# Will this change to a Trainium2 kernel pass its check?

The kernel runs 3 model parts in a row (tinystar, lstm, stablelm) on the 8 cores of one Trainium2 chip. It is written with Tile and Bass and kept as a source tree under src/, which a build step joins into one file. The check builds it, runs it in the instruction-level simulator with the race detector on, and compares the outputs with a reference. The source before the change passes.

## The change

~~~diff
--- a/src/loads.py
+++ b/src/loads.py
@@ -15,9 +15,9 @@
         Gate("kv0"), o0, *up0[:2], *keys[0:2], *up0[2:], down0[0], keys[2], down0[1], kv1, keys[3], down0[2], keys[4],
         down0[3], q1, keys[5], o1, keys[6], *up1[:2],
         Gate("kv1"), *keys[7:9], *up1[2:], *keys[9:11], *down1[:2], keys[11], down1[2], *keys[12:16], down1[3],
-        w_in, w_back, lstm_o, so, sq,
-        Gate("xt"), sk,
-        Gate("state0"), sv,
-        Gate("state1"), *values,
+        w_in, w_back, lstm_o,
+        Gate("xt"), sq,
+        Gate("state0"), sk,
+        Gate("state1"), sv, so, *values,
     ]
 
--- a/src/lstm/state.py
+++ b/src/lstm/state.py
@@ -4,10 +4,10 @@
 def load_state(core, ins):
     arena, nc = core.arena, core.nc
     h0 = arena.tile("h0", [SEQS, WIDTH], BF16, name="h0")
-    nc.sync.dma_start(out=h0[:], in_=ins["lstm_h0"][:, :].rearrange("(j c) n -> c j n", c=8))
+    nc.gpsimd.dma_start(out=h0[:], in_=ins["lstm_h0"][:, :].rearrange("(j c) n -> c j n", c=8))
     c0 = arena.tile("c0", [SEQS, P], BF16, name="c0")
     mine = ins["lstm_c0"][:, :].rearrange("(j c) (b u) -> b c j u", c=8, u=P)[bass.ds(core.pid, 1)].squeeze(0)
-    nc.sync.dma_start(out=c0[:], in_=mine)
+    nc.gpsimd.dma_start(out=c0[:], in_=mine)
     return h0, c0
 def turn_state(core, h0, c0):
     arena, nc, eye = core.arena, core.nc, core.consts.eye
--- a/src/schedule.py
+++ b/src/schedule.py
@@ -28,9 +28,9 @@
         core.consts.load("step", "spread", "split")
         late = []
         def load_rest():
-            core.stable_gains = Columns(core, "stable_gains", 8, stablelm_weights.column_vectors(ins), core.nc.sync)
+            core.stable_gains = Columns(core, "stable_gains", 8, stablelm_weights.column_vectors(ins), core.nc.gpsimd)
             rows = lstm_weights.row_vectors(ins, core.pid) + stablelm_weights.row_vectors(ins)
-            core.rows_late = Rows(core, "rows_late", rows, core.nc.sync)
+            core.rows_late = Rows(core, "rows_late", rows, core.nc.gpsimd)
             late.extend([lstm_state.load_state(core, ins), stablelm_weights.load_angles(core, ins)])
         keys = Keys(core, "turn_keys")
         x, (xt, handover_exchange) = tinystar.run(core, x, load_rest, keys.turn_groups)
@@ -43,9 +43,10 @@
         sent = []
         def between(t, rows):
             if t == 2:
-                sent.append(handover.send_output(core, y0))
                 core.spare.add(stablelm.task(core, keys, angles, rows[0], rows[1], outs[2]))
             core.spare.fill(BUDGET[t])
+            if t == 2:
+                sent.append(handover.send_output(core, y0))
             if t == 4:
                 handover.store_output(core, sent[0], outs[0])
         lstm.run(core, loaded, xt, outs[1], between)
--- a/src/stablelm/weights.py
+++ b/src/stablelm/weights.py
@@ -15,7 +15,7 @@
 def load_angles(core, ins):
     raw = core.arena.tile("angles", [P, 2, ROTARY], BF16, name="angles_raw")
     for i, name in enumerate(("cos", "sin")):
-        core.nc.sync.dma_start(out=raw[:, i, :], in_=ins[f"stablelm_{name}"][:, :].to_broadcast([P, ROTARY]))
+        core.nc.gpsimd.dma_start(out=raw[:, i, :], in_=ins[f"stablelm_{name}"][:, :].to_broadcast([P, ROTARY]))
     return raw
 def cast_angles(core, raw):
     out = core.arena.tile("angles_cast", [P, 2, ROTARY], F32, name="angles")
--- a/src/tinystar/handover.py
+++ b/src/tinystar/handover.py
@@ -27,10 +27,10 @@
     marks = exchange.send(parts, "R p f -> S p R f")
     core.stream.open("xt", marks[1])
 def send_output(core, y0):
-    rows = core.arena.tile("outputs", [P, 8, WIDTH], BF16, name="y0_all")
-    send_to_first(core, rows[:], lambda rank: rows[:, rank, :], y0[:])
+    rows = core.nc.dram_tensor("y0_first", [8 * P, WIDTH], BF16)
+    slots = rows[:, :].rearrange("(m c) d -> c m d", c=8)
+    send_to_first(core, rows[:, :], lambda rank: slots[rank], y0[:])
     return rows
 def store_output(core, rows, out):
-    target = out[:, :].rearrange("(m c) d -> m (c d)", c=8)
-    store_on_first(core, core.nc.sync, target, rows[:].rearrange("m c d -> m (c d)"))
+    store_on_first(core, core.nc.sync, out[:, :], rows[:, :])
 
~~~

## Review

The diff moves weights sq, sk, sv and so to later gates in src/loads.py, moves DMAs to gpsimd, and turns the tile y0_all into a DRAM tensor, so send_output no longer takes the arena spot "outputs". Starting from these diff names: where else do send_to_first, store_on_first, the tag "outputs" and the weights so, sq, sk, sv appear?

~~~text
$ grep -rnE 'send_to_first|store_on_first|"outputs"|\bso\b|\bsq\b|\bsk\b|\bsv\b|y0_all|load_rest|Gate\(|plan' src
src/tinystar/handover.py:1:from src.common.exchange import Gather, send_to_first, store_on_first
src/tinystar/handover.py:30:    rows = core.arena.tile("outputs", [P, 8, WIDTH], BF16, name="y0_all")
src/tinystar/handover.py:31:    send_to_first(core, rows[:], lambda rank: rows[:, rank, :], y0[:])
src/tinystar/handover.py:35:    store_on_first(core, core.nc.sync, target, rows[:].rearrange("m c d -> m (c d)"))
src/tinystar/layer.py:25:def run(core, x, load_rest, turn_keys):
src/tinystar/layer.py:42:            load_rest()
src/schedule.py:30:        def load_rest():
src/schedule.py:36:        x, (xt, handover_exchange) = tinystar.run(core, x, load_rest, keys.turn_groups)
src/common/arena.py:1:from src.common.plan import BANKS, BANK_BYTES, SPOTS
src/common/stream.py:2:from src.common.plan import SLOT, SLOTS
src/common/plan.py:58:    ("outputs", 12288),
src/common/plan.py:70:LATE_WEIGHTS = {"sk": 0, "sv": 8192, "w_in": 36864, "w_back": 45056, "lstm_o": 53248, "so": 55296, "sq": 63488}
src/common/plan.py:78:    ("sq", 512),
src/common/plan.py:93:        return "ring", 4096 * group if group < 4 else LATE_WEIGHTS["sq"] + 4096 * (group - 4)
src/common/exchange.py:30:def send_to_first(core, out, slot, mine):
src/common/exchange.py:41:def store_on_first(core, engine, out, source):
src/lstm/output.py:2:from src.common.exchange import Gather, send_to_first, store_on_first
src/lstm/output.py:42:    send_to_first(core, rows[:, :], lambda rank: slots[rank], mine)
src/lstm/output.py:43:    store_on_first(core, core.nc.sync, out[SEQS * first : SEQS * (first + n), :], rows[:, :])
src/lstm/weights.py:2:from src.common.plan import LATE_WEIGHTS
src/build.py:4:The walk starts at src/main.py. In the joined file each module's top-level names get the module's path as a prefix, so two
src/loads.py:10:    sq, sk, sv, so = stablelm.loads(ins)
src/loads.py:15:        Gate("kv0"), o0, *up0[:2], *keys[0:2], *up0[2:], down0[0], keys[2], down0[1], kv1, keys[3], down0[2], keys[4],
src/loads.py:17:        Gate("kv1"), *keys[7:9], *up1[2:], *keys[9:11], *down1[:2], keys[11], down1[2], *keys[12:16], down1[3],
src/loads.py:18:        w_in, w_back, lstm_o, so, sq,
src/loads.py:19:        Gate("xt"), sk,
src/loads.py:20:        Gate("state0"), sv,
src/loads.py:21:        Gate("state1"), *values,
src/stablelm/output.py:2:from src.common.exchange import Gather, send_to_first, store_on_first
src/stablelm/output.py:15:    w = core.stream.get("so")
src/stablelm/output.py:21:    send_to_first(core, rows[:], lambda rank: rows[:, rank, :], mine[:])
src/stablelm/output.py:22:    store_on_first(core, nc.sync, out[:, :], rows[:].rearrange("b r f -> b (r f)"))
src/stablelm/project.py:66:    q = arena.tile("sq", [P, MINE], BF16, name="sq")
src/stablelm/weights.py:1:from src.common.plan import LATE_WEIGHTS
src/stablelm/weights.py:10:    return out + [Load("so", [P, KT, MINE], [(whole, o)], "ring", LATE_WEIGHTS["so"])]
src/stablelm/cache.py:1:from src.common.plan import values_spot
~~~

The grep showed "outputs" placed at src/common/plan.py:58, LATE_WEIGHTS at line 70 giving sq offset 63488, and line 93 placing something at LATE_WEIGHTS["sq"] as well; send_to_first is at src/common/exchange.py:30. Which names share bytes of the ring with sq, sk, sv and so, and which spot or order do "outputs" and the others have in plan.py?

~~~text
$ cat -n src/common/plan.py | sed -n '44,110p'
44	    ("rows", 9728),
45	    ("wkv", 1536),
46	])
47	_share("const_raw", "hid")
48	_share("kv", "mixed")
49	_share("x_first", "mix")
50	_share("gains_rows", "x")
51	_share("y0t", "hid")
52	_late = _lay(_work, [
53	    ("xt", 9216),
54	    ("x_mine", 1536),
55	    ("step", 3456),
56	    ("y1_mine", 2048),
57	    ("y1", 4096),
58	    ("outputs", 12288),
59	    ("sx", 2048),
60	    ("query_blocks", 2048),
61	    ("v_new", 512),
62	    ("scores", 2048),
63	    ("top", 256),
64	    ("spread_max", 512),
65	])
66	_share("y0", "sx")
67	_share("x_raw", "query_blocks")
68	_share("y2_mine", "v_new")
69	_share("smix", "spread_max")
70	LATE_WEIGHTS = {"sk": 0, "sv": 8192, "w_in": 36864, "w_back": 45056, "lstm_o": 53248, "so": 55296, "sq": 63488}
71	_gap = _ring + 16384
72	_lay(_gap, [
73	    ("sxn", 2048),
74	    ("sh", 4096),
75	    ("qk", 2048),
76	    ("turning", 1024),
77	    ("product", 1024),
78	    ("sq", 512),
79	    ("angles_cast", 64),
80	], _gap + 20480)
81	_lay(_gap, [
82	    ("shifted", 2048),
83	    ("weight_blocks", 4096),
84	    ("new_diagonal", 1024),
85	    ("srec", 2048),
86	    ("smix_half", 2048),
87	    ("sx_mine", 512),
88	    ("smix_all", 4096),
89	    ("y2", 4096),
90	], _gap + 20480)
91	def values_spot(group):
92	    if group < 6:
93	        return "ring", 4096 * group if group < 4 else LATE_WEIGHTS["sq"] + 4096 * (group - 4)
94	    return "keys", 4096 * (group - 6)
95	BANKS = {
96	    "wide": (0, 2, 2),
97	    "queries": (0, 1, 2),
98	    "turn_keys": (2, 1, 2),
99	    "narrow": (4, 1, 2),
100	    "total": (6, 1, 2),
101	    "up": (4, 1, 4),
102	    "gates": (0, 1, 4),
103	    "rows": (4, 1, 1),
104	    "late": (5, 1, 2),
105	    "qkv": (5, 2, 1),
106	    "odd": (7, 1, 1),
107	}
~~~

plan.py puts value groups 0 to 3 at ring bytes 0 to 16384, over sk (0) and sv (8192), and groups 4 and 5 from 63488, over sq. From core.stream in the diff and src/common/stream.py in the grep: how does the stream order loads, gates, places and reuse of ring bytes, and what does get do?

~~~text
$ cat -n src/common/stream.py | sed -n '1,80p'
1	from src.common.order import SYNC
2	from src.common.plan import SLOT, SLOTS
3	from src.common.types import BF16
4	SEMAPHORES = 12
5	RUN, SHORT_RUN = 1536, 256
6	class Load:
7	    def __init__(self, name, shape, parts, spot=None, at=0, run=RUN):
8	        self.name, self.shape, self.parts, self.spot, self.at, self.run = name, shape, parts, spot, at, run
9	class Gate:
10	    def __init__(self, name):
11	        self.name = name
12	class Stream:
13	    def __init__(self, core, items):
14	        self.core, self.items, self.next, self.slot, self.count = core, list(items), 0, 0, 0
15	        self.landed = [core.tc.alloc_semaphore(f"landed{i}") for i in range(SEMAPHORES)]
16	        self.tiles, self.marks, self.gate = {}, {}, None
17	    def open(self, name, mark):
18	        self.marks[name] = mark
19	    def start(self, name):
20	        while name not in self.tiles:
21	            self._step()
22	    def run_ahead(self, count):
23	        for _ in range(count):
24	            if self.next == len(self.items) or (isinstance(self.items[self.next], Gate) and self.items[self.next].name not in self.marks):
25	                return
26	            self._step()
27	    def get(self, name, ahead=4):
28	        self.start(name)
29	        self.run_ahead(ahead)
30	        return self.tiles[name]
31	    def _step(self):
32	        item, core = self.items[self.next], self.core
33	        self.next += 1
34	        if isinstance(item, Gate):
35	            self.gate = self.marks[item.name]
36	            return
37	        if item.spot is None:
38	            spot, at = "ring", self.slot % SLOTS * SLOT
39	            self.slot += 1
40	        else:
41	            spot, at = item.spot, item.at
42	        tile = core.arena.tile(spot, item.shape, BF16, at=at, name=f"w_{item.name}")
43	        landed = self.landed[self.count % SEMAPHORES]
44	        self.count += 1
45	        done = {(landed, 16 * len(item.parts)): [tile[:]]}
46	        with core.tc.tile_critical(name=f"load_{item.name}", done=done) as section:
47	            for pick, source in item.parts:
48	                core.nc.sync.dma_start(out=pick(tile), in_=source, max_dma_last_dim=item.run).then_inc(landed, 16)
49	        if self.gate is not None:
50	            core.tc.add_manual_dep(section, self.gate.ins.name, SYNC, reason="bulk loads wait for the exchange")
51	        self.tiles[item.name] = tile
52	def whole(tile):
53	    return tile[:]
~~~

stream.py showed that Stream loads in list order on nc.sync, rotates 12 landed semaphores, adds a manual dependency on self.gate, and looks up self.marks at lines 23 to 35. From its open, start, run_ahead and get: which code opens the marks state0, state1 and xt, and in which order are sq, sk, sv, so and the values fetched?

~~~text
$ grep -rnE 'stream\.|stream_|spare|values_spot|LATE_WEIGHTS|state\{|"state|Load\(' src
src/tinystar/handover.py:28:    core.stream.open("xt", marks[1])
src/tinystar/layer.py:41:            core.stream.start("up01")
src/tinystar/project.py:19:    w = core.stream.get(f"kv{i}")
src/tinystar/project.py:28:    core.stream.open(f"kv{i}", mark)
src/tinystar/project.py:31:    w = core.stream.get(f"q{i}")
src/tinystar/weights.py:9:    kv = Load(f"kv{i}", [P, KT, 2 * HEAD], [
src/tinystar/weights.py:13:    q = Load(f"q{i}", [P, KT, WIDTH], [(whole, spread(w["q"]))])
src/tinystar/weights.py:14:    o = Load(f"o{i}", [P, KT, WIDTH], [(whole, w["o"].rearrange("(k p) n -> p k n", p=P))])
src/tinystar/weights.py:18:        ups.append(Load(f"up{i}{j}", [P, KT, WIDTH], [(whole, spread(w["up"][:, cut]))]))
src/tinystar/weights.py:19:        downs.append(Load(f"down{i}{j}", [P, KT, WIDTH], [(whole, spread(w["down"][cut, :]))]))
src/tinystar/residual.py:12:    w = core.stream.get(f"o{i}")
src/tinystar/residual.py:15:def feed_forward(core, i, x, h, spare, times):
src/tinystar/residual.py:21:            w = core.stream.get(f"up{i}{j // KT}")
src/tinystar/residual.py:25:            spare()
src/tinystar/residual.py:29:    weights = [core.stream.get(f"down{i}{j}") for j in range(HIDDEN // WIDTH)]
src/schedule.py:22:        core.stream.start("q0")
src/schedule.py:42:        core.spare.add(keys.task())
src/schedule.py:47:                core.spare.add(stablelm.task(core, keys, angles, rows[0], rows[1], outs[2]))
src/schedule.py:48:            core.spare.fill(BUDGET[t])
src/schedule.py:52:        core.spare.finish()
src/common/core.py:10:        self.spare = Background()
src/common/plan.py:23:    ("state", 3072),
src/common/plan.py:25:    ("state_mine", 384),
src/common/plan.py:70:LATE_WEIGHTS = {"sk": 0, "sv": 8192, "w_in": 36864, "w_back": 45056, "lstm_o": 53248, "so": 55296, "sq": 63488}
src/common/plan.py:91:def values_spot(group):
src/common/plan.py:93:        return "ring", 4096 * group if group < 4 else LATE_WEIGHTS["sq"] + 4096 * (group - 4)
src/lstm/step.py:41:        mine = core.arena.tile("state_mine", [P, SEQS], BF16, at=192 * (t % 2), name=f"mine{t}")
src/lstm/step.py:49:        self.tile = core.arena.tile("state", [P, KT, SEQS], BF16, at=1536 * ((t + 1) % 2), name=f"state{t + 1}")
src/lstm/step.py:50:        self.exchange = Gather(core, [self.tile[:]], "state")
src/lstm/step.py:53:        self.core.stream.open(f"state{self.t}", mark)
src/lstm/output.py:34:    core.stream.open(f"rows{t}", mark)
src/lstm/layer.py:10:    w_in, w_back, w_o = stream.get("w_in"), stream.get("w_back"), stream.get("lstm_o")
src/lstm/state.py:14:    state = arena.tile("state", [P, KT, SEQS], BF16, at=0, name="state0")
src/lstm/weights.py:2:from src.common.plan import LATE_WEIGHTS
src/lstm/weights.py:11:    at = LATE_WEIGHTS
src/lstm/weights.py:13:        Load("w_in", [P, KT, 4, P], gate_blocks(ins["lstm_w_in"], pid), "ring", at["w_in"]),
src/lstm/weights.py:14:        Load("w_back", [P, KT, 4, P], gate_blocks(ins["lstm_w_back"], pid), "ring", at["w_back"]),
src/lstm/weights.py:15:        Load("lstm_o", [P, KT, P], [(whole, ins["lstm_w_o"][:, :].rearrange("(k p) n -> p k n", p=P))], "ring", at["lstm_o"]),
src/loads.py:20:        Gate("state0"), sv,
src/loads.py:21:        Gate("state1"), *values,
(50 lines in all)
~~~

The grep showed state marks opened at src/lstm/step.py:53 and row marks at src/lstm/output.py:34; its cap hid the stablelm getters. From src/stablelm/project.py:66 in the first grep, whose tag "sq" is also laid out in the gap: in what order does the projection get sq, sk and sv, and what is read from where?

~~~text
$ cat -n src/stablelm/project.py | sed -n '1,76p'
1	from src.common.matmul import accumulate
2	from src.common.norm import normalize
3	from src.common.types import ACT, ALU, BF16, F32, P, X
4	from src.stablelm.config import BLOCKS, EPS, HEAD, HEADS, MINE, ROTARY, SEQS, UNIQUE
5	def take_rows(core, first, second):
6	    x = core.arena.tile("sx", [P, UNIQUE], BF16, name="sx")
7	    core.nc.gpsimd.tensor_copy(x[0:96, :], first[:].rearrange("s r u -> s (r u)"))
8	    core.nc.vector.tensor_copy(x[96:P, :], second[0:32, :, :].rearrange("s r u -> s (r u)"))
9	    return x
10	def normed(core, x):
11	    arena, nc = core.arena, core.nc
12	    xn = arena.tile("sxn", [P, UNIQUE], BF16, name="sxn")
13	    normalize(core, xn[:], x[:], UNIQUE, EPS, "s", chunk=512)
14	    h = arena.tile("sh", [P, 2, BLOCKS, SEQS], BF16, name="sh")
15	    view = xn[:].rearrange("t (p k) -> t k p", k=BLOCKS)
16	    banks = [arena.bank("late", [P, BLOCKS // 2, SEQS], BF16, turn=j, name=f"sh_bank{j}") for j in range(2)]
17	    for k in range(BLOCKS):
18	        nc.tensor.transpose(banks[k // 4][:, k % 4, :], view[:, k, :], core.consts.eye[:])
19	    for k in range(BLOCKS // 2):
20	        for a in range(2):
21	            for j in (k, k + 4):
22	                source, out = banks[j // 4][:, j % 4, :], h[:, a, j, :]
23	                gain, bias = core.stable_gains.at("g", a, j), core.stable_gains.at("b", a, j)
24	                if j < 4:
25	                    nc.vector.tensor_scalar(out, source, gain, bias, ALU.mult, ALU.add)
26	                else:
27	                    nc.scalar.activation(out, source, ACT.Identity, bias=bias, scale=gain)
28	    return h
29	def queries_keys_values(core, h):
30	    bank = core.arena.bank("qkv", [P, 3, MINE], F32, name="sqkv_bank")
31	    ones = core.consts.ones[0:1, 0:SEQS]
32	    for i, name in enumerate(("q", "k", "v")):
33	        w = core.stream.get(f"s{name}")
34	        pairs = [(h[:, a, k, :], w[:, BLOCKS * a + k, :]) for a in range(2) for k in range(BLOCKS)]
35	        accumulate(core.nc, bank[:, i, :], pairs + [(ones, core.rows_late.at(f"s_b_{name}", 0, MINE))])
36	        yield 2.1
37	    return bank
38	def rotated(core, bank, angles):
39	    arena, nc = core.arena, core.nc
40	    qk = arena.tile("qk", [P, 2 * HEADS, HEAD], F32, name="qk")
41	    source = bank[:, 0:2, :].rearrange("b i (h e) -> b (i h) e", e=HEAD)
42	    nc.scalar.copy(qk[:, :, 2 * ROTARY :], source[:, :, 2 * ROTARY :])
43	    shape = [P, 2 * HEADS, ROTARY]
44	    cos, sin = (angles[:, i, :].unsqueeze(1).to_broadcast(shape) for i in range(2))
45	    lo, hi = source[:, :, 0:ROTARY], source[:, :, ROTARY : 2 * ROTARY]
46	    part = lambda i: arena.tile("turning", shape, F32, at=256 * i, name=f"turning{i}")
47	    a, b, c, d = (part(i) for i in range(4))
48	    nc.vector.tensor_tensor(a[:], lo, cos, ALU.mult)
49	    nc.vector.tensor_tensor(b[:], hi, sin, ALU.mult)
50	    nc.vector.tensor_tensor(c[:], hi, cos, ALU.mult)
51	    nc.vector.tensor_tensor(d[:], lo, sin, ALU.mult)
52	    nc.vector.tensor_tensor(qk[:, :, 0:ROTARY], a[:], b[:], ALU.subtract)
53	    nc.vector.tensor_tensor(qk[:, :, ROTARY : 2 * ROTARY], c[:], d[:], ALU.add)
54	    return qk
55	def new_scores(core, qk):
56	    arena, nc = core.arena, core.nc
57	    product = arena.tile("product", [P, HEADS, HEAD], F32, name="product")
58	    nc.vector.tensor_tensor(product[:], qk[:, 0:HEADS, :], qk[:, HEADS:, :], ALU.mult)
59	    out = arena.tile("small", [P, HEADS], F32, at=384, name="new_scores")
60	    nc.vector.tensor_reduce(out[:], product[:], X, ALU.add)
61	    return out
62	def turned_queries(core, qk):
63	    arena, nc = core.arena, core.nc
64	    out = arena.tile("query_blocks", [P, SEQS, 2, 2, 2], BF16, name="query_blocks")
65	    nc.gpsimd.memset(out[:], 0.0)
66	    q = arena.tile("sq", [P, MINE], BF16, name="sq")
67	    nc.vector.tensor_copy(q[:].rearrange("b (h e) -> b h e", e=HEAD), qk[:, 0:HEADS, :])
68	    bank = arena.bank("odd", [P, 2, SEQS], BF16, name="sq_bank")
69	    for i in range(2):
70	        nc.tensor.transpose(bank[:, i, :], q[:, i * P : (i + 1) * P], core.consts.eye[:])
71	    for half in range(2):
72	        for par in range(2):
73	            target = out[half * HEAD : (half + 1) * HEAD, :, half, :, par].rearrange("e b i -> e i b")
74	            source = bank[par * HEAD : (par + 1) * HEAD, :, :]
75	            (nc.vector.tensor_copy if par else nc.scalar.copy)(target, source)
76	    return out
~~~

The stream items and their gates depend on when the loop calls between and when the state marks open. In what order does src/schedule.py allocate, send, store, fill and run the background task around its hunk in the diff?

~~~text
$ cat -n src/schedule.py | sed -n '1,56p'
1	from contextlib import ExitStack
2	from src.common.core import Core
3	from src.common.stream import Stream
4	from src.common.vectors import Columns, Rows
5	from src.loads import bulk
6	from src.lstm import layer as lstm
7	from src.lstm import state as lstm_state
8	from src.lstm import weights as lstm_weights
9	from src.stablelm import layer as stablelm
10	from src.stablelm import weights as stablelm_weights
11	from src.stablelm.cache import Keys
12	from src.tinystar import handover
13	from src.tinystar import layer as tinystar
14	from src.tinystar import weights as tinystar_weights
15	BUDGET = (2.3, 1.2, 5, 6, 6, 6, 6, 6)
16	def run(tc, ins, outs):
17	    with ExitStack() as stack:
18	        core = Core(stack, tc)
19	        stack.enter_context(tc.manual_schedule())
20	        x = tinystar.load_tokens(core, ins)
21	        core.stream = Stream(core, bulk(core, ins))
22	        core.stream.start("q0")
23	        core.load_consts()
24	        core.consts.load("eye")
25	        core.gains = Columns(core, "gains", 6, tinystar_weights.column_vectors(ins), core.nc.scalar)
26	        core.consts.cast("eye")
27	        core.rows = Rows(core, "rows", tinystar_weights.row_vectors(ins), core.nc.scalar)
28	        core.consts.load("step", "spread", "split")
29	        late = []
30	        def load_rest():
31	            core.stable_gains = Columns(core, "stable_gains", 8, stablelm_weights.column_vectors(ins), core.nc.sync)
32	            rows = lstm_weights.row_vectors(ins, core.pid) + stablelm_weights.row_vectors(ins)
33	            core.rows_late = Rows(core, "rows_late", rows, core.nc.sync)
34	            late.extend([lstm_state.load_state(core, ins), stablelm_weights.load_angles(core, ins)])
35	        keys = Keys(core, "turn_keys")
36	        x, (xt, handover_exchange) = tinystar.run(core, x, load_rest, keys.turn_groups)
37	        loaded, angles = late
38	        y0 = handover.round_output(core, x)
39	        handover.send_input(core, y0, handover_exchange)
40	        keys.role = "late"
41	        keys.turn_groups(1)
42	        core.spare.add(keys.task())
43	        sent = []
44	        def between(t, rows):
45	            if t == 2:
46	                sent.append(handover.send_output(core, y0))
47	                core.spare.add(stablelm.task(core, keys, angles, rows[0], rows[1], outs[2]))
48	            core.spare.fill(BUDGET[t])
49	            if t == 4:
50	                handover.store_output(core, sent[0], outs[0])
51	        lstm.run(core, loaded, xt, outs[1], between)
52	        core.spare.finish()
~~~

In src/schedule.py the change puts spare.fill(BUDGET[2]), with budget 5, ahead of send_output, which reads y0; plan.py line 66 shares y0 with sx, which take_rows places at src/stablelm/project.py:6 and writes at lines 7 and 8. From that: which lines call take_rows and yield costs, and how does the Background of src/common/core.py:10 spend a budget?

~~~text
$ grep -rnE 'take_rows|yield|class Background|def (fill|finish|add|task|turn_groups)\b|budget|next\(|spent|"y0"|BATCH|GROUPS' src
src/tinystar/handover.py:7:    y0 = core.arena.tile("y0", [P, WIDTH], BF16, name="y0")
src/common/plan.py:66:_share("y0", "sx")
src/common/tasks.py:1:class Background:
src/common/tasks.py:4:    def add(self, task):
src/common/tasks.py:6:    def fill(self, budget):
src/common/tasks.py:7:        while budget > 0 and self.tasks:
src/common/tasks.py:8:            cost = next(self.tasks[0], None)
src/common/tasks.py:12:                budget -= cost
src/common/tasks.py:13:    def finish(self, task=None):
src/stablelm/config.py:12:GROUPS = SEQS // GROUP_SEQS
src/stablelm/layer.py:6:def task(core, keys, angles, first, second, out):
src/stablelm/layer.py:8:    x = project.take_rows(core, first, second)
src/stablelm/layer.py:10:    yield 5.0
src/stablelm/layer.py:11:    bank = yield from project.queries_keys_values(core, h)
src/stablelm/layer.py:18:    yield 4.0
src/stablelm/layer.py:19:    s = yield from attend.scores(core, keys, queries)
src/stablelm/layer.py:24:    yield 6.0
src/stablelm/layer.py:25:    mix = yield from attend.mixed(core, weights, diagonal, v_new)
src/stablelm/project.py:5:def take_rows(core, first, second):
src/stablelm/project.py:36:        yield 2.1
src/stablelm/cache.py:4:from src.stablelm.config import GROUP_SEQS, GROUPS, SEQS
src/stablelm/cache.py:28:            yield 0.6
src/stablelm/cache.py:29:    def turn_groups(self, n, engines="VS"):
src/stablelm/cache.py:33:    def task(self):
src/stablelm/cache.py:34:        while len(self.tiles) < GROUPS:
src/stablelm/cache.py:35:            yield from self.turn()
src/stablelm/attend.py:18:                yield 0.9
src/stablelm/attend.py:85:                yield 0.9
~~~

The grep showed src/stablelm/layer.py:8 calls take_rows before the task's first yield, fill loops at src/common/tasks.py:7, and the keys task yields 0.6 at src/stablelm/cache.py:28. How many groups does cache.py hold, how many yields per group, and where do the values load?

~~~text
$ cat -n src/stablelm/cache.py | sed -n '1,60p'
1	from src.common.plan import values_spot
2	from src.common.stream import Load
3	from src.common.types import BF16, P
4	from src.stablelm.config import GROUP_SEQS, GROUPS, SEQS
5	def group(cache, g):
6	    view = cache[:, :, :, :].rearrange("b h (sh sl) e -> (h sh) b (sl e)", sl=4)
7	    return view[:, g * GROUP_SEQS : (g + 1) * GROUP_SEQS, :]
8	def flat(tile):
9	    return tile[:].rearrange("p b a n -> p b (a n)")
10	def key_load(ins, g):
11	    return Load(f"keys{g}", [P, GROUP_SEQS, 2, P], [(flat, group(ins["stablelm_k_past"], g))], "keys", 4096 * g)
12	def value_load(ins, g):
13	    return Load(f"values{g}", [P, GROUP_SEQS, 2, P], [(flat, group(ins["stablelm_v_past"], g))], *values_spot(g))
14	class Keys:
15	    def __init__(self, core, role):
16	        self.core, self.tiles, self.role = core, [], role
17	    def turn(self, engines="VS"):
18	        core, nc, g = self.core, self.core.nc, len(self.tiles)
19	        tile = core.stream.get(f"keys{g}", ahead=1)
20	        self.tiles.append(tile)
21	        for half in range(2):
22	            bank = core.arena.bank(self.role, [P, 4, 2, P], BF16, turn=half, name=f"keys_bank{g}{half}")
23	            for b in range(4):
24	                for a in range(2):
25	                    nc.tensor.transpose(bank[:, b, a, :], tile[:, 4 * half + b, a, :], core.consts.eye[:])
26	            copy = nc.vector.tensor_copy if engines[half] == "V" else nc.scalar.copy
27	            copy(tile[:, 4 * half : 4 * half + 4, :, :], bank[:])
28	            yield 0.6
29	    def turn_groups(self, n, engines="VS"):
30	        for _ in range(n):
31	            for _ in self.turn(engines):
32	                pass
33	    def task(self):
34	        while len(self.tiles) < GROUPS:
35	            yield from self.turn()
~~~

The keys task, added first at src/schedule.py:42, is ahead of the stablelm task. From turn_keys and turn_groups, passed at src/schedule.py:36: which lines of src call them and how often, and what are GROUP_SEQS and SEQS?

~~~text
$ grep -rnE 'turn_keys|turn_groups|spare\b|times|GROUP_SEQS =|SEQS =|SEQS, |UNIQUE, |def between|between\(' src
src/tinystar/layer.py:25:def run(core, x, load_rest, turn_keys):
src/tinystar/layer.py:45:            turn_keys(1, "VS")
src/tinystar/layer.py:52:        turn_keys(2, "SS")
src/tinystar/layer.py:54:        feed_forward(core, i, x, h, lambda: turn_keys(1, "VV"), 1 + i)
src/tinystar/layer.py:57:        turn_keys(2, "SS")
src/tinystar/residual.py:15:def feed_forward(core, i, x, h, spare, times):
src/tinystar/residual.py:24:        if first in (18, 9)[:times]:
src/tinystar/residual.py:25:            spare()
src/schedule.py:35:        keys = Keys(core, "turn_keys")
src/schedule.py:36:        x, (xt, handover_exchange) = tinystar.run(core, x, load_rest, keys.turn_groups)
src/schedule.py:41:        keys.turn_groups(1)
src/schedule.py:42:        core.spare.add(keys.task())
src/schedule.py:44:        def between(t, rows):
src/schedule.py:47:                core.spare.add(stablelm.task(core, keys, angles, rows[0], rows[1], outs[2]))
src/schedule.py:48:            core.spare.fill(BUDGET[t])
src/schedule.py:52:        core.spare.finish()
src/common/core.py:10:        self.spare = Background()
src/common/plan.py:98:    "turn_keys": (2, 1, 2),
src/lstm/config.py:1:STEPS, SEQS = 8, 96
src/lstm/output.py:4:from src.lstm.config import KT, SEQS, STEPS
src/lstm/output.py:22:    bank = core.arena.bank("rows", [SEQS, P], F32, name=f"y1_{t}_bank")
src/lstm/output.py:29:    rows = core.arena.tile("y1", [SEQS, 8, P], BF16, at=2048 * t, name=f"y1_{t}")
src/lstm/output.py:31:    mine = core.arena.tile("y1_mine", [SEQS, P], BF16, at=256 * t, name=f"y1_mine{t}")
src/lstm/layer.py:2:from src.lstm.config import SEQS, STEPS
src/lstm/layer.py:12:    late = core.arena.tile("y1_mine", [SEQS, STEPS - EARLY, P], BF16, at=512, name="y1_mine_late")
src/lstm/layer.py:29:        between(t, early)
src/lstm/state.py:3:from src.lstm.config import KT, SEQS, WIDTH
src/lstm/state.py:6:    h0 = arena.tile("h0", [SEQS, WIDTH], BF16, name="h0")
src/lstm/state.py:8:    c0 = arena.tile("c0", [SEQS, P], BF16, name="c0")
src/lstm/state.py:19:            nc.tensor.transpose(bank[:, k, :], h0[:, block * P : (block + 1) * P], eye[0:SEQS, 0:SEQS])
src/lstm/state.py:24:    nc.tensor.transpose(turned[:], c0[:], eye[0:SEQS, 0:SEQS])
src/stablelm/config.py:1:SEQS = 128
src/stablelm/config.py:11:GROUP_SEQS = 8
src/stablelm/project.py:4:from src.stablelm.config import BLOCKS, EPS, HEAD, HEADS, MINE, ROTARY, SEQS, UNIQUE
src/stablelm/project.py:13:    normalize(core, xn[:], x[:], UNIQUE, EPS, "s", chunk=512)
src/stablelm/project.py:64:    out = arena.tile("query_blocks", [P, SEQS, 2, 2, 2], BF16, name="query_blocks")
src/stablelm/cache.py:4:from src.stablelm.config import GROUP_SEQS, GROUPS, SEQS
src/stablelm/cache.py:7:    return view[:, g * GROUP_SEQS : (g + 1) * GROUP_SEQS, :]
src/stablelm/cache.py:11:    return Load(f"keys{g}", [P, GROUP_SEQS, 2, P], [(flat, group(ins["stablelm_k_past"], g))], "keys", 4096 * g)
src/stablelm/cache.py:13:    return Load(f"values{g}", [P, GROUP_SEQS, 2, P], [(flat, group(ins["stablelm_v_past"], g))], *values_spot(g))
(52 lines in all)
~~~

The greps gave 128 / 8 = 16 key groups, two 0.6 yields each (src/stablelm/cache.py:21 and 28), and turn_keys calls at src/tinystar/layer.py:45, 52, 54 and 57. From those lines: how many groups are turned before the background, so does fill(5) at t equal to 2 reach take_rows?

~~~text
$ cat -n src/tinystar/layer.py | sed -n '25,62p'
25	def run(core, x, load_rest, turn_keys):
26	    raw, x = x, core.arena.tile("x", [P, WIDTH], F32, name="x")
27	    core.warm(16, "wide")
28	    for i in range(LAYERS):
29	        every = core.arena.tile("kv_all", [P, 8, 2 * HEAD], BF16, name=f"kv_all{i}")
30	        exchange = Gather(core, [every[:]])
31	        before = None if i else lambda: core.gains.turn("total")
32	        h = normed(core, x if i else raw, i, "g_a", "b_a", f"a{i}", before)
33	        if i == 0:
34	            core.nc.scalar.copy(x[:], raw[:])
35	            qt, kt = padded(core)
36	        keys_and_values(core, i, h, every, exchange)
37	        queries(core, i, h, qt)
38	        attention = Attention(core, i, qt, kt)
39	        if i == 0:
40	            core.consts.cast("step", "spread", "split")
41	            core.stream.start("up01")
42	            load_rest()
43	            core.warm(3, "total")
44	        else:
45	            turn_keys(1, "VS")
46	            core.warm(4, "total")
47	        attention.take(every)
48	        mix = attention.run()
49	        attention_output(core, i, x, mix)
50	        if i == LAYERS - 1:
51	            handover = open_handover(core)
52	        turn_keys(2, "SS")
53	        h = normed(core, x, i, "g_m", "b_m", f"m{i}")
54	        feed_forward(core, i, x, h, lambda: turn_keys(1, "VV"), 1 + i)
55	        if i == 0:
56	            core.stable_gains.turn("total")
57	        turn_keys(2, "SS")
58	    return x, handover
~~~

Turned groups, likely over two layers: 2+1+2, 1+2+2+2, plus 1 at src/schedule.py:41 make 13; three remain, six yields, four at t 0 and two at t 1. So fill at t 2 likely starts take_rows, which allocates sx over y0 before send_output. From arena.tile at src/tinystar/handover.py:7: what does src/common/arena.py do to the older tile?

~~~text
$ cat -n src/common/arena.py | sed -n '1,70p'
1	from src.common.plan import BANKS, BANK_BYTES, SPOTS
2	class Arena:
3	    def __init__(self, stack, tc):
4	        self.tc = tc
5	        self.sbuf = stack.enter_context(tc.sbuf_pool(name="arena", bufs=1))
6	        self.psum = stack.enter_context(tc.psum_pool(name="banks", bufs=1))
7	        self.count = 0
8	    def tile(self, spot, shape, dtype, at=0, name=None):
9	        first, size = SPOTS[spot]
10	        need = _free_bytes(shape, dtype)
11	        assert at + need <= size, f"{spot}: {at} + {need} bytes do not fit in {size}"
12	        self.count += 1
13	        return self.sbuf.tile(shape, dtype, name=name or f"{spot}_{self.count}", offset=first + at)
14	    def bank(self, role, shape, dtype, turn=0, name=None):
15	        first, width, slots = BANKS[role]
16	        assert _free_bytes(shape, dtype) <= width * BANK_BYTES, f"{role}: {shape} does not fit in {width} banks"
17	        self.count += 1
18	        bank = first + width * (turn % slots)
19	        return self.psum.tile(shape, dtype, name=name or f"{role}_{self.count}", offset=bank * BANK_BYTES)
20	def _free_bytes(shape, dtype):
21	    size = 4 if "32" in str(dtype) else 2
22	    for n in shape[1:]:
23	        size *= n
24	    return size
~~~

arena.py line 13 hands a fixed offset to the sbuf pool and keeps no record of older tiles, so the library alone decides what the later y0 read meets. From that sbuf pool: what do the pages say happens to a tile when a later tile takes its bytes and the old one is then read?

~~~text
$ grep -rnE '[Rr]eleas.*(tile|slot|read|wait)|[Oo]verlap.*tile|tile.*overlap|[Dd]eadlock|[Ss]tale' docs
(library or docs, not printed)
~~~

The pages pointed to docs/trainium-docs/programming-models/02-tile.md lines 48, 206 and 246: the first write of a placed SBUF or PSUM tile waits for the last use of tiles written before it on those bytes, a release depends on all accessors, and in a manual_schedule region that orders an engine, the build stops with a deadlock when an instruction needs a slot freed by nothing but a later instruction of that same engine. The engine of send_to_first was not read and is likely gpsimd. Does the early sx stop the changed kernel?

## Verdict

1. The change moves the loads of stable_gains, rows_late, h0, c0 and the angles to gpsimd, reorders late weights, makes y0_all a DRAM tensor, and puts spare.fill before send_output at t 2.
2. y0 and sx share bytes (src/common/plan.py:66). Before, src/schedule.py:46 read y0 before line 48 could start the stablelm task.
3. Key groups: turn_keys at src/tinystar/layer.py:45, 52, 54, 57, over likely two layers, gives 5 + 7; src/schedule.py:41 adds 1. Of 128 / 8 = 16 groups, 3 remain, with 6 yields of 0.6. Budget 2.3 takes four, 1.2 takes two. At t 2 the keys task ends and src/stablelm/layer.py:8 runs take_rows.
4. So sx is placed over y0 and written by gpsimd and vector (src/stablelm/project.py:6-8) before send_output reads y0. The arena (src/common/arena.py:13) keeps no guard; the release of y0 needs all its readers, including the later send. If gpsimd issues that send, its copy into sx waits for its own later instruction: a cycle.
5. Open: the issuing engine in src/common/exchange.py was not read; gpsimd is likely.
6. Values lie over sk, sv and sq (plan.py:93). Get order q, k, v (project.py:32-33) matches the new list. With ahead 4, so and values0 are started by the get of sk at the latest, before the sk and sv matmuls; likely only waits on sync, not proved.
7. The gpsimd loads and DRAM rows stay open, with less weight. The cycle on y0 weighs most.

Forecast: deadlock.

## The check

~~~text
tile_stack_tinystar_lstm_stablelm.py: 36 modules, 1320 lines
E   concourse.bass_interp.DeadlockException: Deadlock detected!
E   Tile w_values0_2913 (needed by I-4883, InstRemoteWaitInc from src/common/stream.py:46) is waiting for a slot of tag 'offset=15680 bytes=4096 bufs=1 align_bytes=32' of pool 'arena' (bufs=1); live tiles on the bytes of that tag's free slots: w_sk_2202.
E   Tile sx_2477 (needed by I-2478, InstTensorCopy from src/stablelm/project.py:7) is waiting for a slot of tag 'offset=187584 bytes=2048 bufs=1 align_bytes=32' of pool 'arena' (bufs=1); live tiles on the bytes of that tag's free slots: y0_1982.
E   If tiles on the same bytes must be live at the same time, give one of them other bytes, for example with offset= or a larger ring window.
Core 0 deadlocked waiting for tile slot w_values0_2913 (space=SB, bytes=524288, tag=Some("offset=15680 bytes=4096 bufs=1 align_bytes=32_arena_95")) in I-4883
Core 0 deadlocked waiting for tile slot sx_2477 (space=SB, bytes=262144, tag=Some("offset=187584 bytes=2048 bufs=1 align_bytes=32_arena_95")) in I-2478
Core 0 deadlocked waiting for tile slot sx_2477 (space=SB, bytes=262144, tag=Some("offset=187584 bytes=2048 bufs=1 align_bytes=32_arena_95")) in I-2479
(cores stuck: [0]; every core's waits and its program are in check.log)
1 failed
~~~

## Finding the cause

The build stopped with sx (written at src/stablelm/project.py:7) waiting for the slot held by y0, as the early fill would give; values0 waits for sk as well. With y0_all gone, the spot "outputs" at src/common/plan.py:58 may be free for sx. From _share and _lay: what lies in the work region under "outputs" and until which phase?

~~~text
$ cat -n src/common/plan.py | sed -n '1,70p'
1	SBUF_BYTES = 192 * 1024
2	BANK_BYTES = 2048
3	SLOT = 9216
4	SLOTS = 8
5	SPOTS = {}
6	def _lay(first, table, limit=SBUF_BYTES):
7	    for name, size in table:
8	        assert name not in SPOTS and first % 32 == 0, name
9	        SPOTS[name] = (first, size)
10	        first += size
11	    assert first <= limit, f"{table[-1][0]} ends at {first}, {first - limit} bytes too far"
12	    return first
13	def _share(name, owner):
14	    SPOTS[name] = SPOTS[owner]
15	_ring = _lay(0, [
16	    ("fixed", 32),
17	    ("consts", 2688),
18	    ("gains", 384),
19	    ("stable_gains", 128),
20	    ("angles", 32),
21	    ("rows_late", 2816),
22	    ("small", 1024),
23	    ("state", 3072),
24	    ("cell", 768),
25	    ("state_mine", 384),
26	    ("stable_gains_rows", 2048),
27	    ("h0", 2048),
28	    ("c0", 256),
29	])
30	_keys = _lay(_ring, [("ring", SLOT * SLOTS)])
31	_work = _lay(_keys, [("keys", 65536)])
32	_lay(_work, [
33	    ("kt", 4096),
34	    ("vo", 2048),
35	    ("qt", 3072),
36	    ("x", 3072),
37	    ("xn", 1536),
38	    ("h", 1536),
39	    ("kv_all", 2048),
40	    ("pt", 3072),
41	    ("mix", 1536),
42	    ("mixed", 768),
43	    ("hid", 6144),
44	    ("rows", 9728),
45	    ("wkv", 1536),
46	])
47	_share("const_raw", "hid")
48	_share("kv", "mixed")
49	_share("x_first", "mix")
50	_share("gains_rows", "x")
51	_share("y0t", "hid")
52	_late = _lay(_work, [
53	    ("xt", 9216),
54	    ("x_mine", 1536),
55	    ("step", 3456),
56	    ("y1_mine", 2048),
57	    ("y1", 4096),
58	    ("outputs", 12288),
59	    ("sx", 2048),
60	    ("query_blocks", 2048),
61	    ("v_new", 512),
62	    ("scores", 2048),
63	    ("top", 256),
64	    ("spread_max", 512),
65	])
66	_share("y0", "sx")
67	_share("x_raw", "query_blocks")
68	_share("y2_mine", "v_new")
69	_share("smix", "spread_max")
70	LATE_WEIGHTS = {"sk": 0, "sv": 8192, "w_in": 36864, "w_back": 45056, "lstm_o": 53248, "so": 55296, "sq": 63488}
~~~

Summing plan.py lines 53 to 58 from the work base, "outputs" starts 12288 bytes ahead of sx at 187584, and its first 2048 bytes lie over pt, mix and mixed. Placing sx there would part it from y0. From src/common/exchange.py:30 in the first grep: on which engine does send_to_first run, and which reads of y0 does it hold?

~~~text
$ cat -n src/common/exchange.py | sed -n '1,60p'
1	from concourse import mybir
2	from concourse.libnrt import ArmIdentity, PhysicalAddress, logical_to_physical_core_id
3	from concourse.replica_groups import get_dma_mask_from_physical
4	from src.common.types import CORES, GROUP
5	class Gather:
6	    def __init__(self, core, outs, stream=None):
7	        self.outs = outs
8	        self.manager = core.tc.collective(replica_groups=GROUP, shared_outs=outs, sems=len(outs), stream=stream)
9	        self.collective = self.manager.__enter__()
10	    def send(self, parts, pattern, sizes=None):
11	        cc, sent = self.collective, []
12	        for recv, out, mine in zip(cc.sems, self.outs, parts):
13	            inc = cc.remote_dma_broadcast_einops(out, mine, remote_sem=recv, repeat=pattern, sizes=sizes)
14	            sent.append((recv, inc, out))
15	        marks = [cc.wait_inc(recv, inc, acquire=[out]) for recv, inc, out in sent]
16	        self.manager.__exit__(None, None, None)
17	        return marks
18	def route_to_first(arm):
19	    rank = arm.logical % CORES
20	    phys = logical_to_physical_core_id(arm.logical - rank, arm.node_id_4)
21	    first = PhysicalAddress.from_phys(phys, arm.node_id_4)
22	    return rank, first.pnc, first.rid, get_dma_mask_from_physical(arm.pa.phys, first.phys)
23	def arriving_on_first():
24	    sums = {}
25	    for k in range(128):
26	        rank, _, _, mask = route_to_first(arm := ArmIdentity(k, n=128))
27	        sums.setdefault(arm.logical - rank, []).append(bin(mask).count("1"))
28	    (total,) = {sum(counts) for counts in sums.values()}
29	    return total
30	def send_to_first(core, out, slot, mine):
31	    tc, ties_none = core.tc, dict(stream="first", alternate_barrier_sems=True)
32	    with tc.collective(replica_groups=GROUP, shared_outs=[out], sems=2, **ties_none) as cc:
33	        recv, sent = cc.sems
34	        for arm in tc.SwitchCoreId([mybir.EngineType.Pool], n=128):
35	            rank, pid, routing_id, mask = route_to_first(arm)
36	            route = dict(pid=pid, routing_id=routing_id, dma_engine_mask=mask)
37	            cc.remote_dma(slot(rank), mine, remote_sem=recv, local_sem=sent, **route)
38	            cc.wait_inc(sent, bin(mask).count("1"), acquire_for_writing=[mine])
39	            if rank == 0:
40	                cc.wait_inc(recv, arriving_on_first(), acquire=[out])
41	def store_on_first(core, engine, out, source):
42	    engine.dma_start(out=out, in_=source, cond=core.pid < 1)
~~~

The diff changes src/tinystar/handover.py, which also defines round_output and send_input, both users of y0 at src/schedule.py:38 and 39. Which tiles do they place, and what is the present text of send_output?

~~~text
$ cat -n src/tinystar/handover.py | sed -n '1,40p'
1	from src.common.exchange import Gather, send_to_first, store_on_first
2	from src.common.types import BF16, P
3	from src.tinystar.config import KT, TOKENS, WIDTH
4	FIRST = 32
5	SOON = 24
6	def round_output(core, x):
7	    y0 = core.arena.tile("y0", [P, WIDTH], BF16, name="y0")
8	    core.nc.vector.tensor_copy(y0[:], x[:])
9	    return y0
10	CUTS = ((FIRST, FIRST + SOON), (FIRST + SOON, TOKENS))
11	def open_handover(core):
12	    tiles, at = [], 0
13	    for i, (lo, hi) in enumerate(CUTS):
14	        tiles.append(core.arena.tile("xt", [P, 8, KT, hi - lo], BF16, at=at, name=f"xt{i}"))
15	        at += 16 * KT * (hi - lo)
16	    return tiles, Gather(core, [t[:].rearrange("p r k m -> p r (k m)") for t in tiles])
17	def send_input(core, y0, exchange):
18	    arena, eye, parts, at = core.arena, core.consts.eye, [], 0
19	    bank = arena.bank("narrow", [P, KT, TOKENS], BF16, turn=0, name="y0t_bank")
20	    for k in range(KT):
21	        core.nc.tensor.transpose(bank[:, k, :], y0[:, k * P : (k + 1) * P], eye[:])
22	    for i, (lo, hi) in enumerate(CUTS):
23	        packed = arena.tile("y0t", [P, KT, hi - lo], BF16, at=at, name=f"y0t{i}")
24	        core.nc.vector.tensor_copy(packed[:], bank[:, :, lo:hi])
25	        parts.append(packed[:].rearrange("p k m -> p (k m)"))
26	        at += 2 * KT * (hi - lo)
27	    marks = exchange.send(parts, "R p f -> S p R f")
28	    core.stream.open("xt", marks[1])
29	def send_output(core, y0):
30	    rows = core.nc.dram_tensor("y0_first", [8 * P, WIDTH], BF16)
31	    slots = rows[:, :].rearrange("(m c) d -> c m d", c=8)
32	    send_to_first(core, rows[:, :], lambda rank: slots[rank], y0[:])
33	    return rows
34	def store_output(core, rows, out):
35	    store_on_first(core, core.nc.sync, out[:, :], rows[:, :])
~~~

exchange.py lines 34 to 38 put the send on Pool arms and let its wait free y0, so gpsimd's copy into sx waits for a later Pool instruction; handover.py line 7 places y0 in the spot that src/common/plan.py:66 shares with sx, and lines 17 to 26 make packed copies under y0t. Before placing sx elsewhere: which lines of src name the spots sx, outputs or y0, and which DRAM rows does src make?

~~~text
$ grep -rnE '"(sx|outputs|y0)"|dram_tensor|LAYERS =' src
src/tinystar/handover.py:7:    y0 = core.arena.tile("y0", [P, WIDTH], BF16, name="y0")
src/tinystar/handover.py:30:    rows = core.nc.dram_tensor("y0_first", [8 * P, WIDTH], BF16)
src/tinystar/config.py:1:LAYERS = 2
src/common/plan.py:58:    ("outputs", 12288),
src/common/plan.py:59:    ("sx", 2048),
src/common/plan.py:66:_share("y0", "sx")
src/lstm/output.py:40:    rows = core.nc.dram_tensor(f"y1_from{first}", [SEQS * n, 8 * P], BF16)
src/stablelm/project.py:6:    x = core.arena.tile("sx", [P, UNIQUE], BF16, name="sx")
~~~

The grep found "sx" placed at src/stablelm/project.py:6 alone, "y0" at src/tinystar/handover.py:7 alone, and "outputs" named in src/plan lines only, at src/common/plan.py:58; src/tinystar/config.py:1 confirms two layers. Does the build get past both slot waits once sx takes the unused bytes of "outputs" and y0 keeps its own?

The message names sx, written at src/stablelm/project.py:7, waiting for the slot of y0. src/common/plan.py:66 gives both offset 187584. In src/schedule.py the change moved send_output behind spare.fill. By t 2, 12 + 1 of 16 key groups are turned before the loop, and six yields of 0.6 at t 0 and t 1 finish the other three, so fill(5) enters take_rows at once. Its gpsimd copy needs y0 released, but y0 is still to be read by the send, whose arms run on Pool (src/common/exchange.py:34-38) after that copy: a cycle. The values0 wait on sk likely follows from it, since the matmul that reads sk needs h, made from sx. The same change left "outputs" (plan.py:58) without a tile.

~~~diff
--- a/src/common/plan.py
+++ b/src/common/plan.py
@@ -55,15 +55,14 @@
     ("step", 3456),
     ("y1_mine", 2048),
     ("y1", 4096),
-    ("outputs", 12288),
-    ("sx", 2048),
+    ("sx", 12288),
+    ("y0", 2048),
     ("query_blocks", 2048),
     ("v_new", 512),
     ("scores", 2048),
     ("top", 256),
     ("spread_max", 512),
 ])
-_share("y0", "sx")
 _share("x_raw", "query_blocks")
 _share("y2_mine", "v_new")
 _share("smix", "spread_max")
~~~

The build likely orders every instruction, since sx no longer waits for y0 and the bytes it takes held only tiles of the finished first model. The values0 wait should go with it, and the check likely passes; the ring order of the late weights is the remaining doubt.

~~~text
tile_stack_tinystar_lstm_stablelm.py: 36 modules, 1319 lines
Relative error of output 0 in the simulator: 4.516e-03
Relative error of output 1 in the simulator: 4.788e-03
Relative error of output 2 in the simulator: 5.883e-03
1 passed
~~~

The fix was run again with one part left out at a time (lines of the changed kernel):
- src/common/plan.py:58: needed; without it: E   KeyError: 'y0'
- src/common/plan.py:66: needed; without it: E   concourse.bass_interp.DeadlockException: Deadlock detected!

## Why

The build's scheduler stopped with sx waiting for a slot held by y0; src/common/plan.py:66 put both on the same bytes. The change to src/schedule.py moved send_output behind spare.fill. At t 2 the keys task was used up, so the fill entered take_rows, whose gpsimd copy into sx (src/stablelm/project.py:7) was written ahead of the send that reads y0 on Pool (src/common/exchange.py:34-38). src/schedule.py:19 orders every engine as written; in such a region, 02-tile.md says, the compile ends in a deadlock if an instruction needs a slot freed by nothing but a later one of its own engine.

Giving sx the unused "outputs" bytes passed; restoring the share brought a deadlock back.

Here y0 and sx on shared bytes held with the send before the fill and failed with it after; separate bytes held with it after.

Read before the verdict: src/common/plan.py:44-110, src/common/stream.py:1-80, src/stablelm/project.py:1-76, src/schedule.py:1-56, src/stablelm/cache.py:1-60, src/tinystar/layer.py:25-62, src/common/arena.py:1-70.
